# Will this change to a Trainium2 kernel pass its check?

The kernel runs 4 model parts in a row (deberta, vae, musicgen, opt350) on the 8 cores of one Trainium2 chip. It is written with Tile and Bass and kept as a source tree under src/, which a build step joins into one file. The check builds it, runs it in the instruction-level simulator with the race detector on, and compares the outputs with a reference. The source before the change passes.

## The change

~~~diff
--- a/src/common/exchange.py
+++ b/src/common/exchange.py
@@ -44,22 +44,23 @@
         sync.dma_start(out=self.out[0 : self.rows, :], in_=self.in_, cond=first)
         sync.dma_start(out=self.out[self.rows : 8 * self.rows, :], in_=self.landing, cond=first)
 class Spread:
-    def __init__(self, env, out, rows):
-        self.env, self.out, self.rows = env, out, rows
-        self.x = Exchange(env, [out], alternate_barrier_sems=True)
+    def __init__(self, env, out, chunk):
+        self.env, self.out, self.chunk = env, out, chunk
+        self.x = Exchange(env, [out, chunk], sems=2)
     def send(self, in_):
-        env, out, rows, cc, arrived = self.env, self.out, self.rows, self.x.cc, self.x.sems[0]
-        senders = out.shape[0] // rows
+        env, chunk, cc, (arrived, last) = self.env, self.chunk, self.x.cc, self.x.sems
         for arm in arms(env.tc):
             me = arm.rank
-            if me < senders:
-                at = out[rows * me : rows * (me + 1), :]
+            if me < 2:
+                at = chunk[8 * me : 8 * me + 8, :]
                 for dst in range(8):
                     if dst != me:
-                        cc.remote_dma(at, in_, remote_sem=arrived, **arm.to(dst))
-                env.nc.gpsimd.dma_start(out=at, in_=in_)
+                        cc.remote_dma(at, in_[8 * dst : 8 * dst + 8, :], remote_sem=arrived, **arm.to(dst))
+                env.nc.gpsimd.dma_start(out=at, in_=in_[8 * me : 8 * me + 8, :])
             else:
-                cc.wait_entry_barrier(synchronizes=[out])
-            cc.wait_inc(arrived, sum(arm.increments(src, me) for src in range(senders) if src != me), acquire=[out])
+                cc.wait_entry_barrier(synchronizes=[chunk])
+            cc.wait_inc(arrived, sum(arm.increments(src, me) for src in range(2) if src != me), acquire=[chunk])
+        inc = cc.remote_dma_broadcast_einops(self.out, chunk, remote_sem=last, repeat="R (s i) f -> S (s R i) f", sizes={"s": 2})
+        cc.wait_inc(last, inc, acquire=[self.out])
         self.x.close()
 
--- a/src/musicgen/layer.py
+++ b/src/musicgen/layer.py
@@ -37,7 +37,7 @@
         self.cv = self._copy("cv", rows_product(env, self.w["cv"], memt, KM, T))
     def take(self, odd_rows):
         mine, self.got = self.buf("mine"), self.buf("got")
-        x = Spread(self.env, self.got[:], 64)
+        x = Spread(self.env, self.got[:], self.buf("chunk")[0:16, :])
         odd_rows(mine[:64, :])
         x.send(mine[:64, :])
     def _open(self):
--- a/src/musicgen/plan.py
+++ b/src/musicgen/plan.py
@@ -17,6 +17,7 @@
     Buf("m_w_down", (KF, D), BF, "v3", "o2"),
     Buf("m_mask", (T,), BF, "v3", "m1"),
     Buf("m_mine", (512,), BF, "v3", "m1"),
+    Buf("m_chunk", (512,), BF, "v3", "m1"),
     Buf("m_got", (512,), BF, "v3", "m1"),
     Buf("m_x1", (D,), BF, "m1", "m2"),
     Buf("m_x2", (D,), BF, "m2", "o2"),
~~~

## Review

The diff rewrites Spread in src/common/exchange.py to use Exchange with two outputs and sems=2 in place of alternate_barrier_sems. From that hunk: how does Exchange set up its semaphores and its close?

~~~text
$ cat -n src/common/exchange.py | sed -n '1,66p'
1	from contextlib import ExitStack
2	from src.common.routes import arms
3	CHIP = [list(range(8))]
4	class Exchange:
5	    def __init__(self, env, outs, sems=1, **how):
6	        self.env, self._stack = env, ExitStack()
7	        self.cc = self._stack.enter_context(env.tc.collective(replica_groups=CHIP, shared_outs=outs, sems=sems, **how))
8	        self.sems = self.cc.sems
9	    def close(self):
10	        self._stack.close()
11	    def _broadcast(self, out, in_, slot, **pattern):
12	        inc = self.cc.remote_dma_broadcast_einops(out, in_, remote_sem=self.sems[slot], **pattern)
13	        self.cc.wait_inc(self.sems[slot], inc, acquire=[out])
14	    def gather(self, out, in_, slot=0):
15	        self._broadcast(out, in_, slot, repeat="R p f -> S p R f")
16	    def scatter(self, out, in_, slot=0):
17	        self._broadcast(out, in_, slot, rearrange="R p (S f) -> S p R f")
18	    def neighbours(self, out, first, last, slot=0):
19	        cc, n, arrived = self.cc, first.shape[0], self.sems[slot]
20	        for arm in arms(self.env.tc):
21	            me, total = arm.rank, 0
22	            for to, at, src in ((me + 1, 0, last), (me - 1, n, first)):
23	                if 0 <= to < 8:
24	                    cc.remote_dma(out[at : at + n, :], src, remote_sem=arrived, **arm.to(to))
25	                    total += arm.increments(to, me)
26	            cc.wait_inc(arrived, total, acquire=[out])
27	class Collect:
28	    def __init__(self, env, name, in_, out, rows):
29	        self.env, self.out, self.rows, self.in_ = env, out, rows, in_
30	        self.landing = env.nc.dram_tensor(name, [7 * rows, in_.shape[1]], in_.dtype)[:, :]
31	        x = Exchange(env, [self.landing], stream="collect", alternate_barrier_sems=True)
32	        cc, arrived = x.cc, x.sems[0]
33	        for arm in arms(env.tc):
34	            if arm.rank:
35	                at = self.landing[rows * (arm.rank - 1) : rows * arm.rank, :]
36	                cc.remote_dma(at, in_, remote_sem=arrived, **arm.to(0))
37	            else:
38	                cc.wait_entry_barrier(synchronizes=[self.landing])
39	                cc.wait_inc(arrived, sum(arm.increments(src, 0) for src in range(1, 8)), acquire=[self.landing])
40	        x.close()
41	    def store(self):
42	        sync = self.env.nc.sync
43	        first = sync.partition_id() < 1
44	        sync.dma_start(out=self.out[0 : self.rows, :], in_=self.in_, cond=first)
45	        sync.dma_start(out=self.out[self.rows : 8 * self.rows, :], in_=self.landing, cond=first)
46	class Spread:
47	    def __init__(self, env, out, rows):
48	        self.env, self.out, self.rows = env, out, rows
49	        self.x = Exchange(env, [out], alternate_barrier_sems=True)
50	    def send(self, in_):
51	        env, out, rows, cc, arrived = self.env, self.out, self.rows, self.x.cc, self.x.sems[0]
52	        senders = out.shape[0] // rows
53	        for arm in arms(env.tc):
54	            me = arm.rank
55	            if me < senders:
56	                at = out[rows * me : rows * (me + 1), :]
57	                for dst in range(8):
58	                    if dst != me:
59	                        cc.remote_dma(at, in_, remote_sem=arrived, **arm.to(dst))
60	                env.nc.gpsimd.dma_start(out=at, in_=in_)
61	            else:
62	                cc.wait_entry_barrier(synchronizes=[out])
63	            cc.wait_inc(arrived, sum(arm.increments(src, me) for src in range(senders) if src != me), acquire=[out])
64	        self.x.close()
~~~

Exchange opens env.tc.collective with shared_outs, sems and extra options; Spread's old form used one semaphore plus alternate_barrier_sems, and close pops the context. The lines import arms from src/common/routes.py without its body. From the layer.py hunk: when is Spread built relative to mine and got, and what follows take?

~~~text
$ cat -n src/musicgen/layer.py | sed -n '1,80p'
1	from src.common.env import ACT, ALU
2	from src.common.exchange import Exchange, Spread
3	from src.common.heads import causal_mask, two_heads
4	from src.common.norms import RowStats, gained_transpose, normalize, normalize_halves
5	from src.common.pipeline import Group
6	from src.common.pipeline import run as pipeline
7	from src.common.products import columns_product, rows_product, sum_parts, transposed
8	from src.common.weave import ANY
9	from src.musicgen.config import D, DM, EPS, KD, KF, KM, MASKED, OWN_D, SCALE, T
10	from src.musicgen.weights import Weights
11	NEXT = 24
12	HALVES = (slice(0, 512), slice(512, 1024))
13	class Layer:
14	    def __init__(self, env):
15	        self.env, self.weights = env, Weights(env)
16	        self.w, self.buf = self.weights.w, lambda n: env.arena(f"m_{n}")
17	    def _copy(self, name, ps, scale=None, act=False):
18	        t, nc = self.buf(name), self.env.nc
19	        if act:
20	            nc.scalar.activation(out=t[:], in_=ps, func=ACT.Copy, scale=scale or 1.0)
21	        elif scale is None:
22	            nc.vector.tensor_copy(out=t[:], in_=ps)
23	        else:
24	            nc.vector.tensor_scalar_mul(t[:], ps, scale)
25	        return t
26	    def prepare(self):
27	        nc = self.env.nc
28	        self.weights.cols.turn()
29	        self.mask, self.pick = self.buf("mask"), self.buf("pick")
30	        causal_mask(self.env, self.mask, MASKED)
31	        nc.gpsimd.memset(self.pick[:], 0.0)
32	        nc.gpsimd.affine_select(out=self.pick[:], in_=self.pick[:], pattern=[[-1, NEXT]], compare_op=ALU.not_equal, fill=0.125, base=NEXT - T, channel_multiplier=1)
33	    def source(self):
34	        env = self.env
35	        memt = transposed(env, self.buf("memT"), self.weights.mem, DM)
36	        self.ckt = self._copy("ckT", columns_product(env, self.w["ck"], memt, KM, T))
37	        self.cv = self._copy("cv", rows_product(env, self.w["cv"], memt, KM, T))
38	    def take(self, odd_rows):
39	        mine, self.got = self.buf("mine"), self.buf("got")
40	        x = Spread(self.env, self.got[:], 64)
41	        odd_rows(mine[:64, :])
42	        x.send(mine[:64, :])
43	    def _open(self):
44	        self.all = self.buf("all")
45	        self.x = Exchange(self.env, [self.all[:]])
46	    def _transposed(self, stats, halves, norm, times=1):
47	        mean, rs = stats.finish(EPS)
48	        self.env.consts.warm(self.env, 4)
49	        t, ht, cols = self.buf("t"), self.buf("hT"), self.weights.cols
50	        if times == 1:
51	            normalize_halves(self.env, halves, mean, rs, [t[:, at] for at in HALVES])
52	        else:
53	            normalize(self.env, halves[0], mean, rs, t[:, HALVES[0]])
54	        gained_transpose(self.env, t, T, KD // times, cols[f"g_{norm}"], cols[f"b_{norm}"], ht, times)
55	        return ht
56	    def _add_output(self, weight, mt, x, name, meanwhile):
57	        env, nc = self.env, self.env.nc
58	        self.x.gather(self.all[:], mt[:])
59	        self.x.close()
60	        banks = [env.banks("a") for _ in HALVES]
61	        for ps, half in zip(banks, x):
62	            nc.tensor.matmul(ps[:], lhsT=env.consts.ident[:], rhs=half, start=True, stop=False)
63	        env.tc.no_sync_barrier()
64	        meanwhile()
65	        env.tc.no_sync_barrier()
66	        y, stats = self.buf(name), RowStats(env, T, 2)
67	        for h, (ps, at) in enumerate(zip(banks, HALVES)):
68	            for r in range(KD):
69	                nc.tensor.matmul(ps[:], lhsT=self.all[:, r, :], rhs=self.w[weight][:, r, at], start=False, stop=r == KD - 1)
70	            stats.add(h, ps[:])
71	        for ps, at in zip(banks, HALVES):
72	            nc.scalar.copy(out=y[:, at], in_=ps[:])
73	        return y, stats, [ps[:] for ps in banks]
74	    def self_attention(self, meanwhile):
75	        env = self.env
76	        self._open()
77	        stats = RowStats(env, T, 1)
78	        stats.add(0, self.got[:])
79	        ht = self._transposed(stats, [self.got[:]], "a", 2)
80	        qt = self._copy("qT", columns_product(env, self.w["q"], ht, KD, T), -SCALE)
~~~

Take obtains mine and got through env.arena, builds Spread, runs odd_rows, then sends; self_attention reads got in stats.add and in its transposed step. The chunk buffer is one more arena buffer in plan.py. Where is an arena, its Buf and its phases such as m1 and v3 defined and used in src?

~~~text
$ grep -rnE 'class Arena|class Buf|Arena\(|\.take\(|arena\.(enter|go|at|step|move|open|close|phase|start)|"v3"|"m1"|Spread|alternate_barrier' src
src/opt350/plan.py:6:    Buf("o_vec", (128,), BF, "v3", "m3"),
src/opt350/plan.py:8:    *(Buf(f"o_w_{n}", (KD, 128), BF, "v3", "o1") for n in "qkv"),
src/opt350/plan.py:9:    Buf("o_kp", (B, 2 * E), BF, "v3", "m3"),
src/opt350/plan.py:10:    Buf("o_vp", (B, 2 * E), BF, "v3", "o1"),
src/opt350/plan.py:12:    Buf("o_w_o", (KD, D), BF, "m1", "o1"),
src/stages.py:1:STAGES = ("d_in", "d_att", "d_mlp", "v1", "v2", "v3", "m1", "m2", "m3", "o1", "o2")
src/deberta/plan.py:35:    Buf("d_down", (KF, D), BF, "d_in", "v3"),
src/deberta/plan.py:37:    Buf("d_vec2T", (60,), F32, "d_att", "v3"),
src/deberta/plan.py:42:    Buf("dm_y", (D,), BF, "v1", "v3"),
src/deberta/plan.py:43:    *(Buf(f"dr_{n}", (KD, OWN_REST), t, "d_mlp", "v3") for n, t in (("z", F32), ("c", F32), ("w", BF), ("x1T", BF), ("yT", BF))),
src/deberta/plan.py:44:    Buf("dr_hid", (KF, OWN_REST), BF, "v1", "v3"),
src/deberta/plan.py:45:    Buf("dr_y", (D,), BF, "v2", "m1"),
src/musicgen/layer.py:2:from src.common.exchange import Exchange, Spread
src/musicgen/layer.py:40:        x = Spread(self.env, self.got[:], 64)
src/musicgen/plan.py:5:    Buf("m_vec", (128,), BF, "v1", "m1"),
src/musicgen/plan.py:6:    Buf("m_vecT", (48,), F32, "v3", "m3"),
src/musicgen/plan.py:7:    Buf("m_mem", (DM,), BF, "v1", "m1"),
src/musicgen/plan.py:8:    Buf("m_memT", (KM, T), BF, "m1", "m1"),
src/musicgen/plan.py:9:    *(Buf(f"m_w_{n}", (KM, OWN_D), BF, "v1", "m1") for n in ("ck", "cv")),
src/musicgen/plan.py:10:    Buf("m_ckT", (T,), BF, "m1", "m2"),
src/musicgen/plan.py:11:    Buf("m_cv", (OWN_D,), BF, "m1", "m2"),
src/musicgen/plan.py:12:    *(Buf(f"m_w_{n}", (KD, OWN_D), BF, "v2", "m1") for n in "qkv"),
src/musicgen/plan.py:14:    Buf("m_w_o", (KD, D), BF, "d_mlp", "m1"),
src/musicgen/plan.py:16:    Buf("m_w_up", (KD, OWN_FF), BF, "v3", "m3"),
src/musicgen/plan.py:17:    Buf("m_w_down", (KF, D), BF, "v3", "o2"),
src/musicgen/plan.py:18:    Buf("m_mask", (T,), BF, "v3", "m1"),
src/musicgen/plan.py:19:    Buf("m_mine", (512,), BF, "v3", "m1"),
src/musicgen/plan.py:20:    Buf("m_got", (512,), BF, "v3", "m1"),
src/musicgen/plan.py:21:    Buf("m_x1", (D,), BF, "m1", "m2"),
src/musicgen/plan.py:23:    Buf("m_t", (D,), BF, "m1", "m3"),
src/musicgen/plan.py:24:    Buf("m_hT", (KD, T), BF, "m1", "m3"),
src/musicgen/plan.py:25:    *(Buf(f"m_{n}", (T,), BF, "m1", "m2") for n in ("qT", "kT", "v", "mixT")),
src/musicgen/plan.py:26:    Buf("m_p", (2, T), F32, "m1", "m2"),
src/musicgen/plan.py:27:    *(Buf(f"m_{n}", (2, T), BF, "m1", "m2") for n in ("pb", "pT")),
src/musicgen/plan.py:28:    Buf("m_all", (8, T), BF, "m1", "m2", 2),
src/musicgen/plan.py:30:    Buf("m_pick", (24,), BF, "v3", "m3"),
src/vae/plan.py:6:    Buf("v_vecT", (52,), F32, "d_mlp", "v3"),
src/vae/plan.py:10:    *(Buf(f"v_w_{n}", (KC, C), BF, "d_mlp", "v3") for n in "qvo"),
src/vae/plan.py:11:    Buf("v_half", (4 * KC,), F32, "d_mlp", "v3"),
src/vae/plan.py:12:    Buf("v_first", (KC,), F32, "d_mlp", "v3"),
(67 lines in all)
~~~

STAGES in src/stages.py puts v3 directly before m1, and m_mine, m_got and m_chunk all span v3 to m1, beside many other buffers; the 40 lines printed of 67 show no arena class. Layer.buf calls env.arena, and Exchange sits in src/common. How does src/common/arena.py, if it exists, place a Buf, and could one more of 1024 bytes (512 elements of BF, likely two bytes) share bytes?

~~~text
$ cat -n src/common/arena.py | sed -n '1,70p'
1	from concourse import mybir
2	from src.common.env import F32
3	ALIGN = 32
4	class Buf:
5	    def __init__(self, name, cols, dtype, first, last, bufs=1):
6	        self.name, self.cols, self.dtype, self.bufs = name, tuple(cols), dtype, bufs
7	        self.first, self.last = first, last
8	        n = mybir.dt.size(dtype)
9	        for c in self.cols:
10	            n *= c
11	        self.slot = -(-n // ALIGN) * ALIGN
12	        self.size = self.slot * bufs
13	def place(bufs, stages, limit):
14	    at = {s: i for i, s in enumerate(stages)}
15	    span = {b.name: (at[b.first], at[b.last]) for b in bufs}
16	    assert len(span) == len(bufs), "two buffers share a name"
17	    order = sorted(bufs, key=lambda b: (-(b.size * (1 + span[b.name][1] - span[b.name][0])), -b.size, b.name))
18	    placed, offsets = [], {}
19	    for b in order:
20	        lo, hi = span[b.name]
21	        busy = sorted((o, o + n) for o, n, l, h in placed if l <= hi and lo <= h)
22	        offset = 0
23	        for a, z in busy:
24	            if a - offset >= b.size:
25	                break
26	            offset = max(offset, z)
27	        assert offset + b.size <= limit, f"no room for {b.name}: {b.size} bytes from {offset}, limit {limit}"
28	        placed.append((offset, b.size, lo, hi))
29	        offsets[b.name] = offset
30	    return offsets
31	def peaks(bufs, stages):
32	    at = {s: i for i, s in enumerate(stages)}
33	    return {s: sum(b.size for b in bufs if at[b.first] <= i <= at[b.last]) for i, s in enumerate(stages)}
34	class Arena:
35	    def __init__(self, env, pool, bufs, stages, limit):
36	        self.pool, self.env = pool, env
37	        self.bufs = {b.name: b for b in bufs}
38	        self.offsets = place(bufs, stages, limit)
39	        self.top = max(self.offsets[b.name] + b.size for b in bufs)
40	    def __call__(self, name):
41	        b = self.bufs[name]
42	        return self.pool.tile([128, *b.cols], b.dtype, name=name, offset=self.offsets[name], bufs=b.bufs)
43	class Banks:
44	    BANK = 2048
45	    def __init__(self, pool, roles):
46	        self.pool, self.roles = pool, roles
47	    def __call__(self, role, dtype=F32, cols=None):
48	        first, width, slots = self.roles[role]
49	        cols = cols or width * self.BANK // mybir.dt.size(dtype)
50	        return self.pool.tile([128, cols], dtype, name=f"ps_{role}", tag=f"ps_{role}", offset=first * self.BANK, bufs=slots)
~~~

The function place in src/common/arena.py gives buffers whose stage spans overlap disjoint bytes and asserts a limit; m_chunk sorts before m_got and m_mine by name at equal size and span, so their offsets may shift, and bytes of ended stages are reused. Take's odd_rows comes from outside layer.py. In src/schedule.py, which likely drives the stages of src/stages.py, what surrounds take?

~~~text
$ cat -n src/schedule.py | sed -n '40,112p'
40	        env.banks = Banks(banks, ROLES)
41	        stages(env)
42	def stages(env):
43	    d, v, m, o = deberta.Layer(env), vae.Layer(env), musicgen.Layer(env), opt350.Layer(env)
44	    env.stream = Stream(env)
45	    d.load_first()
46	    env.consts = Consts(env)
47	    env.consts.warm(env, 8)
48	    hold = env.stream.hold
49	    d.project()
50	    d.attend()
51	    hold(d.mix_main[:])
52	    v.w.convs()
53	    v.w.projections()
54	    m.weights.outputs()
55	    d.main.attention_output(d.mix_main, d.own_main)
56	    v.prepare()
57	    d.main.up()
58	    rest = Filler(env.tc)
59	    rest.add(d.rest.attention_output(d.mix_rest, d.own_rest))
60	    d.main.down(rest.step)
61	    rest.drain()
62	    v.w.turn()
63	    v.share_first(d.main.t, d.cols["g_m"], d.cols["b_m"])
64	    rest.add(d.rest.mlp())
65	    d.main.result(v.xh[:, :, HALO : HALO + OWN], KC)
66	    rest.step(2)
67	    hold(v.got[:8])
68	    m.weights.source()
69	    v.first(rest.step)
70	    rest.step(2)
71	    hold(v.got[:8])
72	    m.weights.projections()
73	    v.second(rest.step)
74	    rest.add(v.w.turn_keys(), first=True)
75	    rest.step(5)
76	    hold(v.all[:])
77	    m.weights.mlp()
78	    o.weights.early()
79	    y0_main = d.collect(d.main)
80	    v.attention(rest.step)
81	    m.take(v.odd_rows)
82	    m.prepare()
83	    rest.drain()
84	    v.all_rows()
85	    y0_main.store()
86	    hold(m.got[:])
87	    o.weights.output()
88	    def first_wait():
89	        m.source()
90	        env.consts.warm(env, 12)
91	    def second_wait():
92	        o.keys()
93	        env.consts.warm(env, 3)
94	    m.self_attention(first_wait)
95	    y0_rest = d.collect(d.rest)
96	    hold(m.all[:])
97	    o.weights.mlp()
98	    m.cross_attention(second_wait)
99	    y0_rest.store()
100	    y1_all = v.collect()
101	    m.mlp()
102	    rest.add(m.output())
103	    rest.step(1)
104	    y1_all.store()
105	    o.attention(m.parts24, rest.step)
106	    o.mlp(rest.step)
107	    rest.drain()
~~~

Take at src/schedule.py line 81 follows the collect at line 79, and hold(m.got[:]) at line 86 depends on got; the limit was not in those lines. Exchange hands its options to tc.collective. Where in the library are alternate_barrier_sems, wait_entry_barrier, wait_inc and remote_dma_broadcast_einops defined?

~~~text
$ grep -rnE 'alternate_barrier_sems|def wait_entry_barrier|def wait_inc|def remote_dma|synchronizes|def collective|class .*Collective|entry_barrier_waited|increments' lib/concourse
(library or docs, not printed)
~~~

The listing placed collective at integration.py line 7088 and the name for alternating barrier sets at bass.py line 1303, but did not show how senders and receivers acquire the barrier or what synchronizes does. In integration.py, at which lines are TileCollectiveContext and its wait_entry_barrier, wait_inc, remote_dma, einops broadcast and closing code?

~~~text
$ grep -rnE '^class TileCollective|    def (wait_entry_barrier|_ensure_entry|wait_inc|remote_dma|remote_dma_broadcast_einops|_[a-z_]*barrier[a-z_]*|close|__exit__|_finish|_acquire[a-z_]*)\(|SETS_IN_TURN|entry_barrier_done|_barrier_(waited|done)|_entered|exit_barrier|end.barrier' lib/concourse/kernels/custom_comms/integration.py
(nothing)
~~~

That pattern matched nothing in integration.py; quad_alltoall.py line 736 derives from TileCollectiveContext, and src calls env.tc.collective. Exchange's lines still leave the barrier's coverage of out and chunk open. In which tile file and at which lines are TileCollectiveContext and its waits written?

~~~text
$ grep -rnE 'class TileCollectiveContext|def wait_entry_barrier\(|SETS_IN_TURN|def _?(wait_for_entry|entry_barrier|ensure_barrier)[a-z_]*\(|stream: str|shared_outs: ' lib/concourse
(library or docs, not printed)
~~~

Those lines put TileCollectiveContext in tile.py at line 603, wait_entry_barrier at 1200 and the once-only wait at 1416. Hazards open: arrived's count for 8-row sends; got or chunk overwritten before the barrier; barrier sets shared without alternation; scheduling across arms; room. Does arm.increments in src/common/routes.py depend on the rows sent?

~~~text
$ cat -n src/common/routes.py | sed -n '1,60p'
1	from concourse.mybir import EngineType
2	from concourse.replica_groups import get_cc_xor_peer_info
3	POOL = [EngineType.Pool]
4	class Arm:
5	    def __init__(self, arm):
6	        self.rank, self._base, self._node = arm.logical % 8, arm.logical - arm.logical % 8, arm.node_id_4
7	    def _peer(self, src, dst):
8	        return get_cc_xor_peer_info(self._base + src, src ^ dst, node_id_4=self._node)
9	    def to(self, dst):
10	        p = self._peer(self.rank, dst)
11	        return dict(pid=p.peer_pid, routing_id=p.peer_routing_id, dma_engine_mask=p.peer_dma_mask)
12	    def increments(self, src, dst):
13	        return self._peer(src, dst).peer_dma_mask.bit_count()
14	def arms(tc):
15	    for arm in tc.SwitchCoreId(POOL):
16	        yield Arm(arm)
~~~

arm.increments counts bits of the peer's engine mask and does not use the rows; the switch runs on Pool. The library search pointed to the once-only wait at tile.py line 1416. Senders and receivers reach the barrier inside arms and the broadcast follows them: is the wait repeated after the arms, and which outs does it cover?

~~~text
$ cat -n lib/concourse/tile.py | sed -n '1396,1470p'
(library or docs, not printed)
~~~

The lines printed so far give no arena limit, so room for m_chunk stays open. The earlier library search placed remote_dma_broadcast_einops at bass.py line 811. The new call splits the partition axis as (s i) with sizes={"s": 2}: which patterns does that function accept or reject?

~~~text
$ cat -n lib/concourse/bass.py | sed -n '811,890p'
(library or docs, not printed)
~~~

Those lines forward the split pattern with its sizes to the Rust part and reject nothing themselves; acceptance stays open. m_chunk's room is also open: the plan lines printed name sizes through KF, D, OWN_D and others. What do the constants and the arena's limit read in src, so that the room in stages v3 and m1 can be weighed?

~~~text
$ grep -rnE 'Arena\(|LIMIT|limit=|SBUF|^(D|E|B|C|T|KD|KF|KC|KM|DM|OWN_[A-Z]+)\b.* = |^[A-Z_]+(, [A-Z_]+)* = [0-9D]' src
src/opt350/config.py:1:B, D, E, S, FF = 24, 1024, 64, 128, 4096
src/opt350/config.py:2:KD = D // 128
src/opt350/config.py:3:OWN_FF = 512
src/opt350/config.py:4:KF = OWN_FF // 128
src/opt350/config.py:5:EPS = 1e-05
src/opt350/config.py:6:SCALE = 0.125
src/opt350/plan.py:4:BH = 2 * B
src/opt350/attention.py:3:BH = 2 * B
src/deberta/config.py:1:T, D, E, FF = 1280, 768, 64, 3072
src/deberta/config.py:2:KD, KF, RT = D // 128, FF // 128, T // 128
src/deberta/config.py:3:EPS = 1e-05
src/deberta/config.py:4:SCALE = 0.125
src/deberta/config.py:6:OWN_MAIN, OWN_REST = 128, 32
src/deberta/config.py:7:BIAS_W = 2559
src/deberta/inputs.py:5:WA, WB, WR = 2432, 1664, 1280
src/deberta/mlp.py:7:PER = 4
src/deberta/attention.py:5:SPLIT = 4
src/musicgen/config.py:1:T, D, DM, E, FF = 128, 1024, 768, 64, 4096
src/musicgen/config.py:2:KD, KM = D // 128, DM // 128
src/musicgen/config.py:3:OWN_D, OWN_FF = 128, 512
src/musicgen/config.py:4:KF = OWN_FF // 128
src/musicgen/config.py:5:EPS = 1e-05
src/musicgen/config.py:6:SCALE = 0.125
src/musicgen/config.py:7:MASKED = 1.0e30
src/musicgen/layer.py:11:NEXT = 24
src/vae/config.py:1:T, C, GROUPS = 1024, 512, 32
src/vae/config.py:2:KC = C // 128
src/vae/config.py:3:OWN = 128
src/vae/config.py:4:EPS = 1e-06
src/vae/config.py:5:SCALE = 0.044194174
src/vae/config.py:6:HALO = 2
src/schedule.py:17:SMALL_SLOTS = 4
src/schedule.py:18:ARENA_BYTES = 188 * 1024
src/schedule.py:39:        env.arena = Arena(env, arena, [*buffers(STAGES[0], STAGES[-1]), *DEBERTA, *VAE, *MUSICGEN, *OPT350], STAGES, ARENA_BYTES)
src/common/arena.py:3:ALIGN = 32
src/common/stream.py:2:RING = 24
src/common/consts.py:6:EVEN, ODD, LEFT_OK, RIGHT_OK, FIRST = 0, 1, 2, 3, 4
src/common/consts.py:7:SEL_LEFT, SEL_RIGHT, SEL_OWN = 8, 16, 24
src/common/consts.py:8:WIDTH = 32
src/common/heads.py:2:E = 64
~~~

Those lines gave the limit, 188 * 1024 bytes in src/schedule.py line 18, and the constants, but not the full list of buffers, so room is weighed, not closed. Acceptance of the split pattern and clearing of the barrier also stay open.

## Verdict

1. The change replaces 64-row sends into got with 8-row sends into chunk, then a broadcast into got; alternate_barrier_sems goes.
2. Values: chunk row 8*s+i on core R holds row 8*R+i of sender s; the pattern puts it at 64*s+8*R+i, the row the old send used. All 16 chunk rows are written.
3. arrived: routes.py lines 12-13 count mask bits, not rows, so 8-row sends keep the counts. last is a second semaphore.
4. Overwrite: chunk and got are both shared_outs. tile.py lines 1416-1429 give the barrier wait once per basic block, so the block after the switch likely waits again before the broadcast. That repetition is harmless is likely, not read.
5. Barrier reuse, the heaviest risk: formerly alternating sets guarded a one-way spread. Now the wait on last announces a broadcast that each peer issues after its own barrier wait; whether this suffices without alternating sets stays open.
6. Placement: arena.py lines 20-28 keep buffers of overlapping stages disjoint. The limit is 188 * 1024 bytes; room for m_chunk is open but likely.
7. Order: in the program the sends come first, then the wait on arrived, then the broadcast; no cycle showed in schedule.py lines 79-87. Pattern acceptance by the Rust part remains open. Weighed together, the kernel likely passes.

Forecast: passes.

## The check

~~~text
tile_stack_deberta_vae_musicgen_opt350.py: 39 modules, 1952 lines
Relative error of output 0 in the simulator: 3.900e-03
Relative error of output 1 in the simulator: 4.738e-03
Relative error of output 2 in the simulator: 5.710e-03
Relative error of output 3 in the simulator: 1.147e-02
1 passed
~~~

## What the pass rests on

The check passed with 1 passed and four relative errors, so the two-step spread holds, though the check does not show why. The weightiest order now is that the broadcast reads chunk after the arrivals named by acquire=[chunk]. The earlier search put wait_entry_barrier at tile.py line 1200: where is wait_inc there, and where does it treat acquire?

~~~text
$ grep -rnE 'def wait_inc|acquire: |acquire_for_writing|never acquire|not acquired' lib/concourse/tile.py
(library or docs, not printed)
~~~

The search pointed to wait_inc at tile.py line 727, with its acquire parameter at line 732. What does the wait order when chunk is missing from acquire?

~~~text
$ cat -n lib/concourse/tile.py | sed -n '727,806p'
(library or docs, not printed)
~~~

By lines 737-782 of tile.py, on one of the block's own semaphores and without block_collective the marker itself executes nothing; a core's own accesses that come later to a buffer which the peers wrote and acquire= names are held for the arrivals, and behind a join of arms a dependent is held for the largest of their counts. The broadcast reads chunk and is an access held by acquire=[chunk]. What does the check print when the wait names in_ in place of chunk?

In Spread.send, the wait on arrived with acquire=[chunk] guards the read of chunk by the broadcast after the switch: it makes each core forward its 16 rows after the senders' rows have landed. With in_ named instead, the same count is announced, but the wait no longer names the buffer that the broadcast reads. On cores 2 to 7 no local write fills chunk, so the broadcast should read its bytes before or while ranks 0 and 1 write them, and the read check or the race detector should stop the run.

~~~diff
--- a/src/common/exchange.py
+++ b/src/common/exchange.py
@@ -59,7 +59,7 @@
                 env.nc.gpsimd.dma_start(out=at, in_=in_[8 * me : 8 * me + 8, :])
             else:
                 cc.wait_entry_barrier(synchronizes=[chunk])
-            cc.wait_inc(arrived, sum(arm.increments(src, me) for src in range(2) if src != me), acquire=[chunk])
+            cc.wait_inc(arrived, sum(arm.increments(src, me) for src in range(2) if src != me), acquire=[in_])
         inc = cc.remote_dma_broadcast_einops(self.out, chunk, remote_sem=last, repeat="R (s i) f -> S (s R i) f", sizes={"s": 2})
         cc.wait_inc(last, inc, acquire=[self.out])
         self.x.close()
~~~

The build should pass and the run should stop at the broadcast's read of chunk, likely with the read check's message on unwritten or conflicting bytes; a RaceCondition on chunk is the less likely form.

~~~text
tile_stack_deberta_vae_musicgen_opt350.py: 39 modules, 1952 lines
E   concourse.bass_interp.WorkerFailure: Worker process crashed during simulation: 3 (exit code 1)
E   Worker 3 raised RuntimeError: Attempt to read data for sbuf tensor m_chunk_4632 (id: 176) accessed memory that's potentially conflicting with
E     - d_up_500 (debug: Some(OpDebugInfo(OpDebugInfoData { op_name: None, tensorizer_id: None, filename: Some("tile_stack_deberta_vae_musicgen_opt350.py"), lineno: Some(65), bass_funcname: Some("common_arena__Arena.__call__"), kernel_name: Some("test_tile_stack_deberta_vae_musicgen_opt350:timed_kernel"), 
E    [len(self.mem_ids) = 280]
E   caused by RuntimeError: in instruction I-6562: OpDebugInfo(OpDebugInfoData { op_name: None, tensorizer_id: None, filename: Some("tile_stack_deberta_vae_musicgen_opt350.py"), lineno: Some(556), bass_funcname: Some("common_exchange__Spread.send"), kernel_name: Some("test_tile_stack_deberta_vae_musicgen_opt350:timed_kernel"), 
1 failed
~~~

## Why

In src/common/exchange.py, ranks 0 and 1 send 8-row pieces into m_chunk, and the broadcast in Spread.send reads m_chunk to fill m_got. The wait on arrived, one of the block's own semaphores and without block_collective, names chunk in acquire=; by wait_inc's docstring in lib/concourse/tile.py, a core's subsequent accesses to a peer-written buffer named there are held for the arrivals. With in_ named instead, the build finished, but worker 3, core 2, stopped in Spread.send: its read of m_chunk met bytes potentially conflicting with d_up. These runs do not isolate the entry barrier, the wait on last or the dropped alternate_barrier_sems. In the source before the change and in the version that passed, the wait on arrived named the buffer that the senders wrote; the run that named another buffer there failed.

Read before the verdict: src/common/exchange.py:1-66, src/musicgen/layer.py:1-80, src/common/arena.py:1-70, src/schedule.py:40-112, src/common/routes.py:1-60, lib/concourse/tile.py:1396-1470, lib/concourse/bass.py:811-890.
